# Will this change to a Trainium2 kernel pass its check?

The kernel runs 3 model parts in a row (nemotron, olmoe, olmo) on the 8 cores of one Trainium2 chip. It is written with Tile and Bass and kept as a source tree under src/, which a build step joins into one file. The check builds it, runs it in the instruction-level simulator with the race detector on, and compares the outputs with a reference. The source before the change passes.

## The change

~~~diff
--- a/src/common/stages.py
+++ b/src/common/stages.py
@@ -8,6 +8,7 @@
     "e.attend",
     "e.rows",
     "e.share",
+    "e.late",
     "e.overflow",
     "e.gather",
     "e.expand",
--- a/src/nemotron/down.py
+++ b/src/nemotron/down.py
@@ -56,6 +56,7 @@
         move_out(L, k, by_columns(L.part_right)[:, k], ps[:], L.rstd_rows[:, 0:1])
     scatter_rows(L, L.parts_right[:], L.part_right[:])
 def send_below(L):
+    below(L, (2,))
     flat = lambda tile: tile[:].rearrange("p q c -> p (q c)")
     L.xchg.scatter(flat(L.parts_below), flat(L.part_below), "R (h S a) f -> S (R h a) f", sizes={"h": 2})
 
--- a/src/nemotron/finish.py
+++ b/src/nemotron/finish.py
@@ -62,6 +62,9 @@
         open_sums(nc, [ps], lambda _: [(dense(L.sel_below[h]), x2[:, at(h, q)]) for h in range(2)])
         add_parts(L, ps, dense(rowsel), L.parts_below, L.parts_below[:, q])
         move_out(L, q, below[:, q], ps[:], L.c_own[0:TR, 2:3])
+    L.rest = right, below
+def send_rest(L):
+    right, below = L.rest
     pieces = [(lambda r: L.right[TR * r : TR * (r + 1), :], right[:])]
     for h in range(2):
         rows, first = slice(LATE * h, LATE * (h + 1)), lambda r: L.below[LATE * r : LATE * (r + 1), :]
--- a/src/nemotron/plan.py
+++ b/src/nemotron/plan.py
@@ -14,11 +14,11 @@
     "tail": Span(SIDE + 24 * KIB, 8 * KIB, "n.project", "n.finish"),
     "part": Span(MID + 54 * KIB, 9216, "n.down", "n.finish"),
     "recv": Span(R3, 4096, "n.down", "n.finish"),
-    "recv_late": Span(R2 + 6144, 5120, "n.down", "e.share"),
-    "x2_rows": Span(R2, 6144, "n.project", "e.share"),
+    "recv_late": Span(R2 + 6144, 5120, "n.down", "e.late"),
+    "x2_rows": Span(R2, 6144, "n.project", "e.late"),
     "x_rows": Span(MID + 8 * KIB, 4096, "n.finish", "n.finish"),
-    "late_rows": Span(SIDE, 5120, "e.share", "e.share"),
-    "keep": Span(R1, 4096, "n.start", "e.share"),
+    "late_rows": Span(R3 + 4096, 5120, "e.late", "e.finish"),
+    "keep": Span(R1, 4096, "n.start", "e.late"),
 }
 BANKS = {
     "warm": 7, "warm_x": 6, "warm_mix": 2, "warm_x2": 6,
--- a/src/olmoe/attend.py
+++ b/src/olmoe/attend.py
@@ -7,13 +7,13 @@
 from src.olmoe.config import D, DC, HD, HL, KT, NEG, SCORE_SCALE, T
 from src.olmoe.loads import load_rest
 def make_room(L):
-    L.st_every = L.sb.shared.tile([N_CORES, 2 * T], F32, "st_every")
+    L.st_every = L.sb.make.tile([N_CORES, 2 * T], F32, "st_every")
     return (L.st_every,)
-def start(L):
+def attend(L):
     load_rest(L)
     transpose_x(L)
     input_rms(L)
-def attend(L):
+    keep_warm(L, 3)
     L.ps_qk, L.ps_v = L.ps("qk", [T, 2, DC]), L.ps("v", [T, DC])
     L.st = L.sb.work.tile([T, 2], F32, "st")
     project(L, L.ps_qk[:, 0], "w_q")
@@ -22,7 +22,6 @@
     row_sum(L, 1)
     rotation_tables(L)
     send_row_sums(L)
-    L.xchg.settle("sum")
     rotate(L)
     project(L, L.ps_v[:], "w_v")
     value_rows(L)
--- a/src/olmoe/finish.py
+++ b/src/olmoe/finish.py
@@ -7,7 +7,7 @@
     L.full = [[L.sb.full.tile([T, DT], BF16, f"full{t}{m}") for m in range(TEAM)] for t in range(2)]
     halves = [t for team in L.full for t in team]
     for t in halves:
-        L.nc.gpsimd.memset(t[:], 0.0)
+        L.nc.vector.memset(t[:], 0.0)
     return L.hid_all, *halves
 def finish(L, x_next):
     L.xchg.hand_on(x_next, slice(0, NEXT_T), L.y[0:NEXT_T, :].unsqueeze(1))
--- a/src/olmoe/plan.py
+++ b/src/olmoe/plan.py
@@ -12,7 +12,8 @@
     "work": Span(MID + 32 * KIB, 20 * KIB, "e.attend", "e.rows"),
     "part": Span(SIDE + 10 * KIB, 4096, "e.rows", "e.rows"),
     "x2_rows": Span(SIDE + 14 * KIB, 4096, "e.share", "e.share"),
-    "shared": Span(R3, 9216, "e.attend", "e.gather"),
+    "x2": Span(R3, 4096, "e.attend", "e.gather"),
+    "parts": Span(R3 + 4096, 4096, "e.attend", "e.share"),
     "hid_all": Span(SIDE + 8 * KIB, 4 * KIB, "e.gather", "e.down"),
     "full": Span(SIDE + 12 * KIB, 8 * KIB, "e.gather", "o.start"),
     "junk": Span(R4, 4096, "e.gather", "e.gather"),
--- a/src/olmoe/rows.py
+++ b/src/olmoe/rows.py
@@ -7,12 +7,13 @@
 from src.olmoe.routing import assign_slots, count_tokens, slots_on_partitions, spread_gates
 TRANSFERS = 2
 def make_room(L):
-    L.parts = L.sb.shared.tile([128, D], BF16, "parts")
-    L.x2 = L.sb.shared.tile([T, D], BF16, "x2")
+    L.parts = L.sb.parts.tile([128, D], BF16, "parts")
+    L.x2 = L.sb.x2.tile([T, D], BF16, "x2")
     return L.parts, L.x2
 def rows(L):
     L.stream.load("e_gate_1", half_loads(L, 1, "w_gate"))
     send_partial_rows(L)
+    L.xchg.settle("sum")
     spread_gates(L)
     spread_expert_gain(L)
     assign_slots(L)
--- a/src/schedule.py
+++ b/src/schedule.py
@@ -30,6 +30,7 @@
 from src.olmoe.overflow import overflow
 from src.olmoe.plan import BANKS as E_BANKS
 from src.olmoe.rows import TRANSFERS, make_room, rows, share
+WARM_X = 8
 WARM_X2 = 10
 WARM_K = 5
 def run(p):
@@ -57,7 +58,8 @@
     e_prepare.finish_constants(e)
     n_finish.fill_selectors(n)
     e.x = e.sb.x.tile([NEXT_T, NEXT_D], BF16, "e_x")
-    with n.xchg.block("sum", (*n_down.make_room(n), e.x), n_down.TRANSFERS, own_sends=True):
+    room = (*n_down.make_room(n), e.x, *e_attend.make_room(e))
+    with n.xchg.block("sum", room, n_down.TRANSFERS + 1, own_sends=True):
         n_down.send_next(n)
         n_finish.own_centers(n, e.ownsel)
         enter("n.finish")
@@ -67,29 +69,27 @@
         e_loads.load_ahead(e, n.xchg.sent(e.x))
         e_prepare.spread_input_gain(e)
         n_down.right(n)
+        n_down.send_below(n)
+        keep_warm(e, WARM_X)
         enter("e.attend")
-        e_attend.start(e)
-        n_down.below(n, (2,))
-        n_down.send_below(n)
+        e_attend.attend(e)
 def olmoe(enter, n, e, o):
-    enter("e.attend")
-    with e.xchg.block("row_sums", e_attend.make_room(e), 1, own_sends=True):
-        e_attend.attend(e)
     n_finish.store_next(n, e.x)
     enter("e.rows")
-    with e.xchg.block("rows", (*make_room(e), *n_finish.make_late_room(n)), TRANSFERS + n_finish.TRANSFERS, own_sends=True):
+    with e.xchg.block("rows", make_room(e), TRANSFERS, own_sends=True):
         rows(e)
         enter("e.share")
         share(e)
+        enter("e.late")
         n_finish.sum_rest(n, e.rowsel)
-        e.xchg.settle("row_sums")
         e.xchg.settle("rows")
     enter("e.overflow")
     overflow(e)
     keep_warm(e, WARM_X2)
     enter("e.gather")
     o.x_halves = o.sb.x_halves.tile([B, 2 * D], BF16, "x_halves")
-    with e.xchg.block("hidden", (*e_finish.make_room(e), o.x_halves), e_finish.TRANSFERS, own_sends=True):
+    room = (*e_finish.make_room(e), o.x_halves, *n_finish.make_late_room(n))
+    with e.xchg.block("hidden", room, e_finish.TRANSFERS + n_finish.TRANSFERS, own_sends=True):
         e_gather(e)
         enter("e.expand")
         e_expand(e)
@@ -101,6 +101,7 @@
         enter("e.finish")
         o_loads.load_values(o)
         e_finish.finish(e, o.x_halves)
+        n_finish.send_rest(n)
         e.xchg.settle("hidden")
         early_keys(o)
 def olmo(enter, n, e, o, p):
~~~

## Review

The change moves the row_sums block into the sum block and shifts late_rows, st_every and parts in memory. Which files does src/ hold, so that the exchange, the plans and the schedule can be opened?

~~~text
$ wc -l src/*
     1 src/NAME
   206 src/build.py
    15 src/common/activations.py
    76 src/common/arena.py
    20 src/common/base.py
    61 src/common/collect.py
    46 src/common/constants.py
    60 src/common/exchange.py
    41 src/common/layer.py
    32 src/common/norms.py
    42 src/common/order.py
    58 src/common/pe.py
    29 src/common/routes.py
    10 src/common/softmax.py
    22 src/common/stages.py
    54 src/common/stream.py
    20 src/common/token_rows.py
    17 src/main.py
   157 src/nemotron/attend.py
    22 src/nemotron/config.py
    60 src/nemotron/down.py
    77 src/nemotron/finish.py
    14 src/nemotron/gathered.py
    62 src/nemotron/loads.py
   121 src/nemotron/norm1.py
    46 src/nemotron/norm2.py
    30 src/nemotron/plan.py
    60 src/nemotron/project.py
    71 src/nemotron/qkv.py
    53 src/nemotron/start.py
    56 src/nemotron/up.py
    41 src/olmo/config.py
    71 src/olmo/finish.py
    53 src/olmo/loads.py
    66 src/olmo/mlp.py
    26 src/olmo/plan.py
    58 src/olmo/prepare.py
    60 src/olmo/project.py
    68 src/olmo/qkv.py
    35 src/olmo/scores.py
    59 src/olmo/values.py
   120 src/olmoe/attend.py
    30 src/olmoe/config.py
    60 src/olmoe/down.py
    80 src/olmoe/experts.py
    23 src/olmoe/finish.py
    31 src/olmoe/loads.py
    54 src/olmoe/overflow.py
    38 src/olmoe/plan.py
    52 src/olmoe/prepare.py
    59 src/olmoe/routing.py
    41 src/olmoe/rows.py
   127 src/schedule.py
  2891 total
~~~

The listing gave 2891 lines of source, with the exchange in src/common/exchange.py at 60 lines. How do block, settle, sent, hand_on and scatter set semaphores, counts and waits, since the change alters block counts and moves settle calls?

~~~text
$ cat -n src/common/exchange.py | sed -n '1,60p'
1	from contextlib import contextmanager
2	from src.common.base import GROUPS, N_CORES
3	from src.common.collect import PointToPoint
4	from src.common.order import let_go
5	SLOTS = "R p f -> S p R f"
6	STACK = "R a f -> S (R a) f"
7	SLICES = "R p S f -> S p R f"
8	COLUMNS = "R p (S f) -> S p R f"
9	TOKEN_ROWS = "R (S a) f -> S (R a) f"
10	def whole(tile):
11	    return tile[(slice(None),) * len(tile.shape)]
12	class Exchange(PointToPoint):
13	    def __init__(self, tc):
14	        self.tc, self.nc = tc, tc.nc
15	        self.cc, self.slots = None, []
16	        self.sends = {}
17	        self.landed = []
18	        self.own, self.sources = None, []
19	        self.unsettled = {}
20	    @contextmanager
21	    def block(self, name, outs, transfers, own_sends=False):
22	        with self.tc.collective(
23	            replica_groups=GROUPS, sems=transfers + own_sends, shared_outs=[whole(t) for t in outs], stream=name
24	        ) as self.cc:
25	            self.slots, self.landed = list(self.cc.sems), list(outs)
26	            self.own, self.sources = self.slots.pop() if own_sends else None, []
27	            if own_sends:
28	                self.unsettled[name] = self.cc, self.own, self.sources
29	            yield self
30	        assert not self.slots, f"{name}: {len(self.slots)} semaphores too many"
31	        self.cc = None
32	    def settle(self, name):
33	        cc, own, sources = self.unsettled.pop(name)
34	        total = len(sources) * self.nc.gpsimd.remote_dma_broadcast_local_sem_inc
35	        cc.wait_inc(own, total, acquire_for_writing=sources, block_collective=True)
36	    def slot(self):
37	        return self.slots.pop(0)
38	    def _broadcast(self, dst, src, **pattern):
39	        sem = self.slot()
40	        inc = self.cc.remote_dma_broadcast_einops(
41	            dst, src, remote_sem=sem, **pattern, **({"local_sem": self.own} if self.own else {})
42	        )
43	        self.sources.append(src)
44	        self.sends.setdefault(dst.tensor.name, []).append(self.cc.last_trigger)
45	        return self.cc.wait_inc(sem, inc, acquire=[dst])
46	    def gather(self, dst, src, pattern=SLOTS):
47	        return self._broadcast(dst, src, repeat=pattern)
48	    def scatter(self, dst, src, pattern=SLICES, sizes=None):
49	        return self._broadcast(dst, src, rearrange=pattern, sizes=sizes)
50	    def hand_on(self, x, rows, src):
51	        columns = x[rows].rearrange("t (g r f) -> t g r f", g=src.shape[1], r=N_CORES)
52	        return self.gather(columns, src, "R p g f -> S p g R f")
53	    def received(self, inst, tile):
54	        for send in self.sent(tile):
55	            let_go(self.tc, inst, send, "the receive semaphore covers the send to oneself")
56	        return inst
57	    def reader(self, tile):
58	        return lambda inst: self.received(inst, tile)
59	    def sent(self, tile):
60	        return self.sends[tile[:].tensor.name]
~~~

block takes transfers plus one own semaphore, and settle waits on own for the number of sources times an increment, with block_collective set. How does schedule.py order the sum, row_sums, rows and hidden blocks before the change?

~~~text
$ cat -n src/schedule.py | sed -n '30,109p'
30	from src.olmoe.overflow import overflow
31	from src.olmoe.plan import BANKS as E_BANKS
32	from src.olmoe.rows import TRANSFERS, make_room, rows, share
33	WARM_X2 = 10
34	WARM_K = 5
35	def run(p):
36	    n = Layer(p, "nemotron", p.outs[0], N_BANKS, warm_cols=128)
37	    e = Layer(p, "olmoe", p.outs[1], E_BANKS)
38	    o = Layer(p, "olmo", p.outs[2], O_BANKS)
39	    nemotron(p.arena.enter, n, e)
40	    olmoe(p.arena.enter, n, e, o)
41	    olmo(p.arena.enter, n, e, o, p)
42	def nemotron(enter, n, e):
43	    enter("n.start")
44	    n_start(n)
45	    enter("n.attend")
46	    n_attend(n)
47	    enter("n.project")
48	    sent = n_project(n)
49	    enter("n.up")
50	    n_loads.load_third(n, [sent])
51	    n.c.fill_rest()
52	    e_prepare.load_small_inputs(e)
53	    e_prepare.make_constants(e)
54	    n_finish.make_selectors(n)
55	    n_expand(n)
56	    enter("n.down")
57	    e_prepare.finish_constants(e)
58	    n_finish.fill_selectors(n)
59	    e.x = e.sb.x.tile([NEXT_T, NEXT_D], BF16, "e_x")
60	    with n.xchg.block("sum", (*n_down.make_room(n), e.x), n_down.TRANSFERS, own_sends=True):
61	        n_down.send_next(n)
62	        n_finish.own_centers(n, e.ownsel)
63	        enter("n.finish")
64	        n_down.below(n, (0, 1))
65	        n_finish.open_next(n)
66	        n_finish.sum_next(n, e.x, e.rowsel)
67	        e_loads.load_ahead(e, n.xchg.sent(e.x))
68	        e_prepare.spread_input_gain(e)
69	        n_down.right(n)
70	        enter("e.attend")
71	        e_attend.start(e)
72	        n_down.below(n, (2,))
73	        n_down.send_below(n)
74	def olmoe(enter, n, e, o):
75	    enter("e.attend")
76	    with e.xchg.block("row_sums", e_attend.make_room(e), 1, own_sends=True):
77	        e_attend.attend(e)
78	    n_finish.store_next(n, e.x)
79	    enter("e.rows")
80	    with e.xchg.block("rows", (*make_room(e), *n_finish.make_late_room(n)), TRANSFERS + n_finish.TRANSFERS, own_sends=True):
81	        rows(e)
82	        enter("e.share")
83	        share(e)
84	        n_finish.sum_rest(n, e.rowsel)
85	        e.xchg.settle("row_sums")
86	        e.xchg.settle("rows")
87	    enter("e.overflow")
88	    overflow(e)
89	    keep_warm(e, WARM_X2)
90	    enter("e.gather")
91	    o.x_halves = o.sb.x_halves.tile([B, 2 * D], BF16, "x_halves")
92	    with e.xchg.block("hidden", (*e_finish.make_room(e), o.x_halves), e_finish.TRANSFERS, own_sends=True):
93	        e_gather(e)
94	        enter("e.expand")
95	        e_expand(e)
96	        o_prepare.load_small_inputs(o)
97	        o_prepare.make_constants(o)
98	        enter("e.down")
99	        o_loads.load_keys(o)
100	        e_down(e)
101	        enter("e.finish")
102	        o_loads.load_values(o)
103	        e_finish.finish(e, o.x_halves)
104	        e.xchg.settle("hidden")
105	        early_keys(o)
106	def olmo(enter, n, e, o, p):
107	    enter("o.start")
108	    with o.xchg.block("olmo", o_qkv.make_room(o), o_finish.TRANSFERS, own_sends=True):
109	        o_qkv.take_x(o)
~~~

The old code settled sum inside attend and row_sums inside the rows block; now st_every is allocated from sb.make at stage n.down. In src/olmoe/plan.py, at which offsets and for which stages do the spans lie?

~~~text
$ cat -n src/olmoe/plan.py | sed -n '1,38p'
1	from src.common.arena import LOW, MID, R1, R2, R3, R4, R5, R6, SIDE, Span
2	from src.common.base import KIB
3	AREAS = {
4	    "w_qkv": Span(SIDE, 24 * KIB, "n.down", "e.attend"),
5	    "w_o": Span(SIDE + 24 * KIB, 8 * KIB, "e.attend", "e.rows"),
6	    "half_0": Span(LOW, 64 * KIB, "n.down", "e.gather"),
7	    "gate_1": Span(MID, 32 * KIB, "e.rows", "e.expand"),
8	    "up_1": Span(MID + 32 * KIB, 32 * KIB, "e.share", "e.expand"),
9	    "w_down": Span(LOW, 64 * KIB, "e.expand", "e.down"),
10	    "x": Span(R4, 4096, "n.down", "e.share"),
11	    "x_work": Span(MID, 8 * KIB, "e.attend", "e.attend"),
12	    "work": Span(MID + 32 * KIB, 20 * KIB, "e.attend", "e.rows"),
13	    "part": Span(SIDE + 10 * KIB, 4096, "e.rows", "e.rows"),
14	    "x2_rows": Span(SIDE + 14 * KIB, 4096, "e.share", "e.share"),
15	    "shared": Span(R3, 9216, "e.attend", "e.gather"),
16	    "hid_all": Span(SIDE + 8 * KIB, 4 * KIB, "e.gather", "e.down"),
17	    "full": Span(SIDE + 12 * KIB, 8 * KIB, "e.gather", "o.start"),
18	    "junk": Span(R4, 4096, "e.gather", "e.gather"),
19	    "late": Span(R2, 11 * KIB, "e.gather", "e.finish"),
20	    "y": Span(R2 + 11 * KIB, 1024, "e.down", "o.start"),
21	    "last": Span(SIDE + 20 * KIB, 2 * KIB, "e.down", "e.down"),
22	    "out": Span(R1, 4096, "e.finish", "o.start"),
23	    "over_weights": Span(SIDE, 32 * KIB, "e.overflow", "e.overflow"),
24	    "over": Span(R2, 12 * KIB, "e.overflow", "e.overflow"),
25	    "rows": Span(R4 + 4096, 5120, "n.up", "e.rows"),
26	    "make": Span(R6, 5984, "n.up", "e.share"),
27	    "const": Span(R5, 5632, "n.up", "e.finish"),
28	}
29	ATTENTION = ("ga", "xT", "g", "r", "st", "qkT", "s", "rn", "pT", "m")
30	ROWS = ("part", "gates", "gm", "slot", "put", "count", "x2")
31	EXPERTS = ("scales", "hidT", "last_rows", "by_token", "dn")
32	BANKS = {
33	    "warm": 7,
34	    "qk": 5, "v": 6, "turns": (0, 1, 2, 3, 4), **dict.fromkeys(ATTENTION + ROWS, "turns"),
35	    "over": (0, 1, 2, 3, 4), "over_out": 5,
36	    "gather": (1, 2, 3, 4), "gate": 0, "up": 5, "last": (6, 1),
37	    "tail": (2, 3, 4, 0, 1), **dict.fromkeys(EXPERTS, "tail"), "y": (5, 6),
38	}
~~~

Some neighbours in memory of olmoe's plan lie in the other plan that the change edits. In src/nemotron/plan.py, which spans does nemotron hold, and until which stage?

~~~text
$ cat -n src/nemotron/plan.py | sed -n '1,30p'
1	from src.common.arena import LOW, MID, R1, R2, R3, SIDE, Span
2	from src.common.base import KIB
3	AREAS = {
4	    "w_up": Span(LOW, 54 * KIB, "n.start", "n.up"),
5	    "w_qkv": Span(SIDE, 30 * KIB, "n.start", "n.attend"),
6	    "w_o": Span(R3, 18 * KIB, "n.start", "n.project"),
7	    "w_down": Span(MID, 54 * KIB, "n.up", "n.down"),
8	    "x": Span(R2, 12 * KIB, "n.start", "n.attend"),
9	    "u": Span(LOW + 54 * KIB, 9984, "n.attend", "n.attend"),
10	    "work": Span(MID, 54 * KIB, "n.start", "n.project"),
11	    "mix_all": Span(MID + 54 * KIB, 9216, "n.attend", "n.project"),
12	    "x2_all": Span(LOW + 54 * KIB, 9216, "n.project", "n.up"),
13	    "norm2": Span(SIDE, 16 * KIB, "n.project", "n.up"),
14	    "tail": Span(SIDE + 24 * KIB, 8 * KIB, "n.project", "n.finish"),
15	    "part": Span(MID + 54 * KIB, 9216, "n.down", "n.finish"),
16	    "recv": Span(R3, 4096, "n.down", "n.finish"),
17	    "recv_late": Span(R2 + 6144, 5120, "n.down", "e.share"),
18	    "x2_rows": Span(R2, 6144, "n.project", "e.share"),
19	    "x_rows": Span(MID + 8 * KIB, 4096, "n.finish", "n.finish"),
20	    "late_rows": Span(SIDE, 5120, "e.share", "e.share"),
21	    "keep": Span(R1, 4096, "n.start", "e.share"),
22	}
23	BANKS = {
24	    "warm": 7, "warm_x": 6, "warm_mix": 2, "warm_x2": 6,
25	    "c_row": 6, "xT": (0, 1, 2, 3, 4, 5, 6), "b_a": 7, "tabs": 3, "rstd": 3, "rep": (0, 4),
26	    "kk": 7, "z": (5, 6, 4), "zv": 2, "kr": 2, "vp": 3, "gt": (1, 7, 3, 3),
27	    "s": (1, 0, 7), "pT": (1, 0, 7), "o": (5, 6, 3), "cb": 4,
28	    "gb2": 3, "x2": (3, 4, 6), "sums": 5, "x2_rows": (7, 0), "tot": 7,
29	    "up": (0, 1, 2, 5, 6), "down": (3, 4, 7, 6, 0, 1, 2, 5, 7), "c_own": 4, "sum": (4, 7, 6, 0), "late_sum": (5, 6, 7),
30	}
~~~

The change splits sum_rest in src/nemotron/finish.py into sum_rest and send_rest and moves late_rows. Which tiles does that file allocate from late_rows and keep, and in what order does it read and send them?

~~~text
$ cat -n src/nemotron/finish.py | sed -n '1,77p'
1	from src.common.base import ACT, ALU, BF16, F32, N_CORES
2	from src.common.constants import clear
3	from src.common.pe import accumulate
4	from src.common.routes import store_on_rank0
5	from src.common.token_rows import SPREAD, STEP, TR, add_parts, by_columns, dense, flat, gather_rows, open_sums
6	from src.nemotron.config import D, NEXT_D, NEXT_T, T
7	from src.nemotron.down import below_columns
8	LATE = (T - NEXT_T) // N_CORES
9	TRANSFERS = 2
10	def make_selectors(L):
11	    nc, keep = L.nc, L.sb.keep.tile
12	    rows = TR + LATE
13	    L.sel_next, *L.sel_below = (keep([rows, TR, STEP], BF16, f"sel_{k}") for k in ("next", "below0", "below1"))
14	    L.own_late = keep([T - NEXT_T, TR, STEP], BF16, "own_late")
15	    clear(nc, L.sel_next, *L.sel_below, L.own_late)
16	def fill_selectors(L):
17	    nc, ident = L.nc, L.c.ident
18	    nc.vector.tensor_copy(L.sel_next[:, :, 0], ident[0 : TR + LATE, 0:TR])
19	    for h, sel in enumerate(L.sel_below):
20	        nc.vector.tensor_copy(sel[:, LATE * h : LATE * (h + 1), 0], ident[0 : TR + LATE, TR : TR + LATE])
21	        own = L.own.part(ident, LATE)[0 : T - NEXT_T]
22	        nc.scalar.copy(out=L.own_late[:, LATE * h : LATE * (h + 1), 0:1], in_=own.unsqueeze(2))
23	def own_centers(L, own):
24	    ps = L.ps("c_own", [SPREAD, 3])
25	    late = dense(L.own_late), L.c_tok[0 : T - NEXT_T, 1:2]
26	    for k, pair in enumerate(((flat(own), L.c_tok[:, 0:1]), (dense(own), L.c_tok[:, 0:1]), late)):
27	        out = ps[0 : pair[0].shape[1], k : k + 1]
28	        accumulate(L.nc, out, [pair], start=k == 0, skip_group_check=True)
29	    L.c_own = L.sb.keep.tile([SPREAD, 3], F32, "c_own")
30	    L.nc.vector.tensor_copy(L.c_own[:, 0:1], ps[:, 0:1])
31	    L.nc.vector.tensor_copy(L.c_own[0:TR, 1:3], ps[0:TR, 1:3])
32	def move_out(L, k, out, ps, center):
33	    if k % 2:
34	        L.nc.scalar.activation(out=out, in_=ps, func=ACT.Identity, bias=center)
35	    else:
36	        L.nc.vector.tensor_scalar(out=out, in0=ps, scalar1=center, scalar2=None, op0=ALU.add)
37	def open_next(L):
38	    L.next_banks = [L.ps("sum", [SPREAD, 512]) for _ in range(4)]
39	    open_sums(L.nc, L.next_banks, lambda n: [(flat(L.sel_next), by_columns(L.x2_rows)[:, n])])
40	def sum_next(L, x_next, rowsel):
41	    rows = L.sb.x_rows.tile([SPREAD, NEXT_D], BF16, "x_rows")
42	    for n, ps in enumerate(L.next_banks):
43	        add_parts(L, ps, flat(rowsel), L.parts, by_columns(L.parts)[:, n])
44	        move_out(L, n, by_columns(rows)[:, n], ps[:], L.c_own[:, 0:1])
45	    gather_rows(L, x_next[:], rows)
46	def make_late_room(L):
47	    L.right = L.nc.dram_tensor("n_right", [NEXT_T, D - NEXT_D], BF16)
48	    L.below = L.nc.dram_tensor("n_below", [T - NEXT_T, D], BF16)
49	    return L.right, L.below
50	def sum_rest(L, rowsel):
51	    nc, x2 = L.nc, by_columns(L.x2_rows)
52	    right = L.sb.late_rows.tile([TR, 1024], BF16, "right_rows")
53	    below = L.sb.late_rows.tile([TR, 3, 512], BF16, "below_rows")
54	    at = lambda h, q: below_columns(h, q) // 512
55	    for q in range(2):
56	        ps = L.ps("late_sum", [TR, 512])
57	        open_sums(nc, [ps], lambda _: [(dense(L.sel_next), x2[:, at(q, 2)])])
58	        add_parts(L, ps, dense(rowsel), L.parts_right, by_columns(L.parts_right)[:, q])
59	        move_out(L, q, by_columns(right)[:, q], ps[:], L.c_own[0:TR, 1:2])
60	    for q in range(3):
61	        ps = L.ps("late_sum", [TR, 512])
62	        open_sums(nc, [ps], lambda _: [(dense(L.sel_below[h]), x2[:, at(h, q)]) for h in range(2)])
63	        add_parts(L, ps, dense(rowsel), L.parts_below, L.parts_below[:, q])
64	        move_out(L, q, below[:, q], ps[:], L.c_own[0:TR, 2:3])
65	    pieces = [(lambda r: L.right[TR * r : TR * (r + 1), :], right[:])]
66	    for h in range(2):
67	        rows, first = slice(LATE * h, LATE * (h + 1)), lambda r: L.below[LATE * r : LATE * (r + 1), :]
68	        place = lambda r, h=h: first(r)[:, 1024 * h : 1024 * (h + 1)]
69	        pieces.append((place, below[rows, 0:2].rearrange("p q c -> p (q c)")))
70	        place = lambda r, h=h: first(r)[:, NEXT_D + 512 * h : NEXT_D + 512 * (h + 1)]
71	        pieces.append((place, below[rows, 2]))
72	    L.xchg.collect(pieces, (L.right, L.below), local=True)
73	def store_next(L, x_next):
74	    store_on_rank0(L.tc, [(L.out[0:NEXT_T, 0:NEXT_D], x_next[:])])
75	def store_rest(L):
76	    moves = [(L.out[0:NEXT_T, NEXT_D:D], L.right[:, :]), (L.out[NEXT_T:T, :], L.below[:, :])]
77	    store_on_rank0(L.tc, moves)
~~~

x_rows lies at MID plus 8 KIB and gate_1 covers MID to MID plus 32 KIB from e.rows, so the gate load may meet a sum source before settle. Which statements of src/olmoe/rows.py, rows and share, come before the new settle of sum?

~~~text
$ cat -n src/olmoe/rows.py | sed -n '1,41p'
1	from src.common.base import BF16
2	from src.common.pe import accumulate, copy_by, in_banks, keep_warm
3	from src.common.token_rows import SPREAD, add_parts, by_columns, flat, gather_rows, open_sums, scatter_rows
4	from src.olmoe.config import D, HL, T
5	from src.olmoe.loads import half_loads
6	from src.olmoe.prepare import spread_expert_gain
7	from src.olmoe.routing import assign_slots, count_tokens, slots_on_partitions, spread_gates
8	TRANSFERS = 2
9	def make_room(L):
10	    L.parts = L.sb.shared.tile([128, D], BF16, "parts")
11	    L.x2 = L.sb.shared.tile([T, D], BF16, "x2")
12	    return L.parts, L.x2
13	def rows(L):
14	    L.stream.load("e_gate_1", half_loads(L, 1, "w_gate"))
15	    send_partial_rows(L)
16	    spread_gates(L)
17	    spread_expert_gain(L)
18	    assign_slots(L)
19	    slots_on_partitions(L)
20	    count_tokens(L)
21	def share(L):
22	    L.stream.load("e_up_1", half_loads(L, 1, "w_up"))
23	    x = by_columns(L.x)
24	    banks = [L.ps("x2", [SPREAD, 512]) for _ in range(4)]
25	    open_sums(L.nc, banks, lambda n: [(flat(L.ownsel), x[:, n])])
26	    keep_warm(L, 14)
27	    send_residual_rows(L, banks)
28	def send_partial_rows(L):
29	    part = L.sb.part.tile([T, D], BF16, "part")
30	    def columns(ps, n):
31	        cols = slice(512 * n, 512 * (n + 1))
32	        accumulate(L.nc, ps, ((L.mixT[:, h], L.w["w_o"][h][:, cols]) for h in range(HL)))
33	    in_banks(L, "part", by_columns(part), 1, columns)
34	    scatter_rows(L, L.parts[:], part[:])
35	def send_residual_rows(L, banks):
36	    rows = L.sb.x2_rows.tile([SPREAD, D], BF16, "x2_rows")
37	    parts, out = by_columns(L.parts), by_columns(rows)
38	    for n, ps in enumerate(banks):
39	        add_parts(L, ps, flat(L.rowsel), L.parts, parts[:, n])
40	        copy_by(L.nc, n)(out=out[:, n], in_=ps[:])
41	    gather_rows(L, L.x2[:], rows)
~~~

send_rest ends in xchg.collect with local set, defined through PointToPoint in src/common/collect.py. How many semaphores does collect take from slots, and which waits or sources does it add?

~~~text
$ cat -n src/common/collect.py | sed -n '1,61p'
1	import concourse.bass as bass
2	from src.common.base import N_CORES
3	from src.common.routes import PORTS, arms, engines_between, port_rows, route_to
4	def _dst(arm, rank, ap, sem):
5	    pid, rid, _ = route_to(arm, rank)
6	    return bass.Dst(ap, rid=rid, pnc=pid, write_sem=sem.sem)
7	def _ports_by_engine(reach):
8	    for engine in range(PORTS):
9	        if reach >> engine & 1:
10	            yield engine, (engine,) if reach == 0xFFFF else (engine, engine ^ 4)
11	class PointToPoint:
12	    def collect(self, pieces, whole, engines=0xFFFF, in_place=False, local=False):
13	        sem, own = self.slot(), self.slot() if local else None
14	        masks = [engines_between(r, 0) & engines for r in range(N_CORES)]
15	        if in_place:
16	            masks[0] = 0
17	        for arm, rank in arms(self.tc):
18	            pid, rid, _ = route_to(arm, 0)
19	            for place, src in pieces if masks[rank] else ():
20	                self.cc.remote_dma(
21	                    place(rank), src, remote_sem=sem, local_sem=own, pid=pid, routing_id=rid,
22	                    dma_engine_mask=masks[rank],
23	                )
24	            if rank == 0:
25	                total = len(pieces) * sum(m.bit_count() for m in masks)
26	                self.cc.wait_inc(sem, total, acquire=[tile[(slice(None),) * len(tile.shape)] for tile in whole])
27	            if local and masks[rank]:
28	                self.cc.wait_inc(
29	                    own, len(pieces) * masks[rank].bit_count(), acquire_for_writing=[src for _, src in pieces],
30	                    block_collective=True,
31	                )
32	    def collect_by_ports(self, place, src, groups):
33	        sems = [self.slot() for _ in groups]
34	        for arm, rank in arms(self.tc):
35	            for sem, ranks in zip(sems, groups):
36	                if rank and rank in ranks:
37	                    self._send_by_ports(arm, 0, place(rank), src, sem)
38	                elif not rank:
39	                    total = sum(engines_between(r, 0).bit_count() for r in ranks)
40	                    self.cc.wait_inc(sem, total, acquire=[place(r)[:] for r in ranks])
41	    def _send_by_ports(self, arm, rank, out, in_, sem):
42	        transfers = []
43	        for engine, ports in _ports_by_engine(route_to(arm, rank)[2]):
44	            rows = [p for port in ports for p in port_rows(port)]
45	            pieces = [([in_[p]], [_dst(arm, rank, out[p], sem)]) for p in rows]
46	            transfers.append(bass.RemoteDMATransfer(dma_engine_mask=1 << engine, pieces=pieces))
47	        self.cc.remote_dma_fused(transfers)
48	    def to_team(self, out, src, size, spared=4):
49	        sem = self.slot()
50	        for arm, rank in arms(self.tc):
51	            me, pieces = rank % size, [[] for _ in range(PORTS)]
52	            for port in range(PORTS):
53	                for n in range(1, size):
54	                    m = (n + me) % size
55	                    for h, p in enumerate(port_rows(port)):
56	                        engine = port if port >= spared else port + 2 * spared + spared * h
57	                        pieces[engine].append(([src[p]], [_dst(arm, rank - me + m, out[p, me], sem)]))
58	            self.cc.remote_dma_fused(
59	                [bass.RemoteDMATransfer(dma_engine_mask=1 << e, pieces=pieces[e]) for e in range(spared, PORTS)]
60	            )
61	            self.cc.wait_inc(sem, (PORTS - spared) * (size - 1), acquire=[out[:]])
~~~

collect takes two slots when local is set, which matches TRANSFERS of 2 in finish.py. x_rows is filled by sum_next and handed to gather_rows. Is the gather_rows of src/common/token_rows.py an exchange send whose source AP is x_rows?

~~~text
$ cat -n src/common/token_rows.py | sed -n '1,20p'
1	from src.common.exchange import STACK, TOKEN_ROWS
2	from src.common.pe import accumulate
3	TR = 16
4	STEP = 7
5	SPREAD = TR * STEP
6	def by_columns(tile):
7	    return tile[:].rearrange("p (n c) -> p n c", c=512)
8	def flat(selector):
9	    return selector[:].rearrange("p a i -> p (a i)")
10	def dense(selector):
11	    return selector[:, :, 0]
12	def scatter_rows(L, parts, part):
13	    L.xchg.scatter(parts, part, TOKEN_ROWS)
14	def gather_rows(L, out, rows):
15	    L.xchg.gather(out, rows[0:SPREAD:STEP], STACK)
16	def open_sums(nc, banks, pairs):
17	    for n, ps in enumerate(banks):
18	        accumulate(nc, ps[:], pairs(n), stop=False)
19	def add_parts(L, ps, selector, parts, column):
20	    accumulate(L.nc, ps[:], [(selector, column)], start=False, each=L.xchg.reader(parts))
~~~

settle names x_rows after the gate load is traced over the same bytes. Where in docs/ is a tile with an explicit offset, its release or its use after a newer tile over the same bytes described?

~~~text
$ grep -rnE 'offset=|overlap|release[sd]?\b.*tile|tile.*release|local_sem' docs
(library or docs, not printed)
~~~

The docs grep pointed to docs/trainium-docs/programming-models/02-tile.md lines 48 to 65, on tiles at offsets, where a first write waits for earlier tiles. What happens there to users of an older tile that are traced after the newer tile's first write?

~~~text
$ cat -n docs/trainium-docs/programming-models/02-tile.md | sed -n '44,92p'
(library or docs, not printed)
~~~

By 02-tile.md line 48, gate_1's first write waits for the last use of x_rows, which likely includes the later settle; that line does not say whether a settle counts as a use. late_rows now lies at R3 plus 4096 up to e.finish, where a span of the third layer could also be placed. Which spans of src/olmo/plan.py start at or before e.finish and at which offsets?

~~~text
$ cat -n src/olmo/plan.py | sed -n '1,26p'
1	from src.common.arena import LOW, MID, R2, R3, R4, R5, R6, SIDE, Span
2	from src.common.base import KIB
3	AREAS = {
4	    "w_qkv": Span(MID, 24 * KIB, "e.down", "o.attend"),
5	    "keys": Span(MID + 24 * KIB, 48 * KIB, "e.down", "o.attend"),
6	    "values": Span(LOW, 48 * KIB, "e.finish", "o.values"),
7	    "w_o": Span(MID, 8 * KIB, "o.values", "o.project"),
8	    "gate_up": Span(MID + 8 * KIB, 64 * KIB, "o.values", "o.mlp"),
9	    "w_down": Span(LOW, 32 * KIB, "o.project", "o.mlp"),
10	    "shared": Span(R3, 9216, "o.start", "o.finish"),
11	    "shared_late": Span(R2, 6176, "o.start", "o.finish"),
12	    "x_halves": Span(SIDE + 22 * KIB, 8 * KIB, "e.gather", "o.start"),
13	    "x": Span(R2 + 6176, 4096, "o.start", "o.mlp"),
14	    "work": Span(R5, 5632, "o.start", "o.values"),
15	    "weights": Span(LOW + 48 * KIB, 16 * KIB, "o.values", "o.values"),
16	    "mlp": Span(SIDE + 8 * KIB, 24 * KIB, "o.project", "o.finish"),
17	    "rows": Span(LOW + 32 * KIB, 10 * KIB, "o.mlp", "o.finish"),
18	    "const": Span(R4, 9216, "e.expand", "o.finish"),
19	    "small": Span(R6, 5984, "e.expand", "o.finish"),
20	}
21	SHORT = ("xt", "v", "t", "kt", "et", "mixt", "mt", "hidt", "warm")
22	LONG = ("qk", "ss", "col", "rot", "s", "mix", "den", "gain", "y", "x1", "gu", "z", "sum")
23	BANKS = {
24	    "short": (0, 1, 2), **dict.fromkeys(SHORT, "short"),
25	    "long": (3, 4, 5, 6, 7), **dict.fromkeys(LONG, "long"),
26	}
~~~

olmo's shared span at R3 starts only at o.start. Does the changed kernel pass the check?

## Verdict

1. The change merges row_sums into sum, settles sum inside rows, moves st_every, and delays the late send into hidden.
2. x_rows (MID+8 KIB, 4096 bytes) is a sum source under gate_1 (MID, 32 KIB). The old settle preceded the gate load; now rows.py line 14 traces the load first, so this weighs most. 02-tile.md line 48 says that a tile placed with offset= gets its first write only after the last use of every tile that was written before it on the same bytes; settle names x_rows in acquire_for_writing (exchange.py 35), so the load likely waits for it. That settle counts as a use is inferred. No line read makes settle need the gate load, so no cycle was found.
3. Counts: sum has n_down.TRANSFERS + 1 transfers plus own; settle multiplies by the length of sources. Hidden takes over the 2 transfers of finish.py, and collect takes two slots when local.
4. late_rows (R3+4096 to R3+9216) follows parts, ending e.share, and lies above x2 (R3 to R3+4096); olmo's shared starts at o.start. collect's executed wait names its sources (collect.py 28-30).
5. sum and rows settle before overflow, so those sends are not open across it.
Outcome: passes.

Forecast: passes.

## The check

~~~text
tile_stack_nemotron_olmoe_olmo_b.py: 51 modules, 2744 lines
Relative error of output 0 in the simulator: 6.171e-03
Relative error of output 1 in the simulator: 7.142e-03
Relative error of output 2 in the simulator: 8.684e-03
1 passed
~~~

## What the pass rests on

The check printed one pass with three relative errors below 1e-02, so the bare verdict holds, though not its reason. The guard to test is the naming of x_rows in settle. What do the docs say on how the race detector treats the source reads of a remote send with a local semaphore?

~~~text
$ grep -rnE '[Rr]ace detector.*(send|remote|RDMA|local_sem|source)|RaceCondition' docs
(library or docs, not printed)
~~~

The send's source reads and their completion may also be modelled in the library. Where in lib/ does code or a stub speak of a race on a remote send's source?

~~~text
$ grep -rnE 'RaceCondition|race detector.*(source|send|remote)|reads? (of )?(its|their|the) sources?.*race' lib/concourse
(library or docs, not printed)
~~~

A second guard might hide the removal: which sends, waits and copies name x_rows, gather_rows or share_sums over the whole of src/, and in which order do they add to the sources of sum?

~~~text
$ grep -rnE 'x_rows|gather_rows|scatter_rows|share_sums|xchg\.(scatter|gather|hand_on)|sources' src
src/nemotron/down.py:3:from src.common.token_rows import by_columns, scatter_rows
src/nemotron/down.py:42:    scatter_rows(L, L.parts[:], part[:])
src/nemotron/down.py:57:    scatter_rows(L, L.parts_right[:], L.part_right[:])
src/nemotron/down.py:61:    L.xchg.scatter(flat(L.parts_below), flat(L.part_below), "R (h S a) f -> S (R h a) f", sizes={"h": 2})
src/nemotron/project.py:51:    L.xchg.gather(L.part[:], hilo[:], "R p a f -> S (R p) a f")
src/nemotron/project.py:60:        L.xchg.scatter(L.x2_rows[rows], mine[:], "R (S a) f -> S a (R f)")
src/nemotron/plan.py:19:    "x_rows": Span(MID + 8 * KIB, 4096, "n.finish", "n.finish"),
src/nemotron/gathered.py:14:        L.xchg.gather(self.tile[:].rearrange("p r n t -> p r (n t)"), mine[:].rearrange("p n t -> p (n t)"))
src/nemotron/finish.py:5:from src.common.token_rows import SPREAD, STEP, TR, add_parts, by_columns, dense, flat, gather_rows, open_sums
src/nemotron/finish.py:41:    rows = L.sb.x_rows.tile([SPREAD, NEXT_D], BF16, "x_rows")
src/nemotron/finish.py:45:    gather_rows(L, x_next[:], rows)
src/common/token_rows.py:12:def scatter_rows(L, parts, part):
src/common/token_rows.py:13:    L.xchg.scatter(parts, part, TOKEN_ROWS)
src/common/token_rows.py:14:def gather_rows(L, out, rows):
src/common/token_rows.py:15:    L.xchg.gather(out, rows[0:SPREAD:STEP], STACK)
src/common/exchange.py:18:        self.own, self.sources = None, []
src/common/exchange.py:26:            self.own, self.sources = self.slots.pop() if own_sends else None, []
src/common/exchange.py:28:                self.unsettled[name] = self.cc, self.own, self.sources
src/common/exchange.py:33:        cc, own, sources = self.unsettled.pop(name)
src/common/exchange.py:34:        total = len(sources) * self.nc.gpsimd.remote_dma_broadcast_local_sem_inc
src/common/exchange.py:35:        cc.wait_inc(own, total, acquire_for_writing=sources, block_collective=True)
src/common/exchange.py:43:        self.sources.append(src)
src/common/norms.py:13:def share_sums(L, every, ps, area, copy):
src/common/norms.py:16:    L.xchg.gather(every[:], mine[:], STACK)
src/olmoe/overflow.py:47:            L.xchg.gather(every[:], hidT[:].rearrange("p k t -> p (k t)"))
src/olmoe/rows.py:3:from src.common.token_rows import SPREAD, add_parts, by_columns, flat, gather_rows, open_sums, scatter_rows
src/olmoe/rows.py:35:    scatter_rows(L, L.parts[:], part[:])
src/olmoe/rows.py:42:    gather_rows(L, L.x2[:], rows)
src/olmoe/finish.py:13:    L.xchg.hand_on(x_next, slice(0, NEXT_T), L.y[0:NEXT_T, :].unsqueeze(1))
src/olmoe/attend.py:2:from src.common.norms import inverse_rms, inverse_sqrt, share_sums, square_sum, times, totals_along, totals_down
src/olmoe/attend.py:63:    share_sums(L, L.st_every, ps[:].rearrange("o i t -> o (i t)"), L.sb.make, L.nc.scalar.copy)
src/olmo/values.py:59:    L.xchg.gather(L.a_all[:], L.a_mine[:], SLOTS)
src/olmo/mlp.py:29:    L.xchg.scatter(L.z_all[:], L.z_mine[:], COLUMNS)
src/olmo/project.py:38:    L.xchg.gather(L.b_all[:], L.b_mine[:])
src/olmo/qkv.py:3:from src.common.norms import inverse_sqrt, share_sums, totals_along
src/olmo/qkv.py:36:    L.ss_mine = share_sums(L, L.ss_all, ps_ss[:].rearrange("o t b -> o (t b)"), L.sb.work, nc.vector.tensor_copy)
~~~

The docs search showed nothing on the detector's treatment of source reads; the src search gave the sends by file, and the changed schedule.py traces those of sum in the order part, x_rows, part_right, part_below, then the row sums of share_sums. The library search pointed to lib/concourse/race_detector.pyi line 141, on completion that is not proved. What does the stub say of a remote send there?

~~~text
$ cat -n lib/concourse/race_detector.pyi | sed -n '75,154p'
(library or docs, not printed)
~~~

The stub did not show by itself when the source read counts as finished. The patch removes x_rows, the second of sum's five sources, from the buffers that settle holds, and leaves the executed count alone. Does the gate load then race with the send?

The settle of sum names x_rows in acquire_for_writing. The changed rows traces the gate_1 load before that settle, and gate_1 covers the bytes of x_rows at MID plus 8 KIB. As the send's completion goes to a local semaphore, Tile itself tracks nothing of it, so the naming likely is what delays the load until the send has read its source. Without it the load likely follows only the waits of the send and the readers of other old tiles there, and may overwrite rows still being sent: a RaceCondition at run time.

~~~diff
--- a/src/common/exchange.py
+++ b/src/common/exchange.py
@@ -32,7 +32,8 @@
     def settle(self, name):
         cc, own, sources = self.unsettled.pop(name)
         total = len(sources) * self.nc.gpsimd.remote_dma_broadcast_local_sem_inc
-        cc.wait_inc(own, total, acquire_for_writing=sources, block_collective=True)
+        held = sources[:1] + sources[2:] if name == "sum" else sources
+        cc.wait_inc(own, total, acquire_for_writing=held, block_collective=True)
     def slot(self):
         return self.slots.pop(0)
     def _broadcast(self, dst, src, **pattern):
~~~

The build should succeed; in the run the race detector likely raises a RaceCondition between the gate_1 DMA write at MID plus 8 KIB and the read of x_rows by the sum broadcast, on one or more workers.

~~~text
tile_stack_nemotron_olmoe_olmo_b.py: 51 modules, 2745 lines
E   concourse.bass_interp.WorkerRaceCondition: Worker process crashed during simulation: 1 (exit code 1), 2 (exit code 1), 3 (exit code 1), 4 (exit code 1), 5 (exit code 1), 6 (exit code 1), 7 (exit code 1), 8 (exit code 1)
E   Worker 1 raised bass_rust.RaceCondition: Single-core race (core 0)
E   WRITE(w_gate1_1_0_2097) without proper synchronization with prior op READ(x_rows_1767) that updates collective_4_88 to 48, but this WRITE only waited on collective_4_88 >= 16. The prior op reads the source of core 0's remote-DMA group 11: 7 of 8 directions arrived; core 0 semaphore 115: arrival value 18, this WRITE is ordered after 32; core 2 semaphore 115: arrival value 22, this WRITE is ordered after 16; core 1 semaphore 115: arrival value 22, this WRITE is ordered after 16; core 6 semaphore 115: arrival value 22, this WRITE is ordered after 16; core 5 semaphore 115: arrival value 20, this WRITE is ordered after 16; core 3 semaphore 115: arrival value 22, this WRITE is ordered after 16; core 4 semaphore 115: arrival value 22, this WRITE is ordered after 16 (semaphore values counted in increments since the start of the program). The current op is SDMA packets on HWDGE queue of SP (qSPDynamicHW) engines 0,1,2,3,4,5,6,7,8,9,10,11,12,13,14,15 (#51 on engine 0).
E   Prior Instruction I-1776 :  PL RemoteDMABroadcastHostgenTriggerAnt wait:S[Activation_88]>=68 out=[dt.bfloat16@e_x_1649_set:[[2048, 128], [1, 2048]]] in=[dt.bfloat16@x_rows_1767_set:[[14336, 16], [1, 2048]]] contiguous_bytes=4096 remote_sem=115 remote_sem_name=collective_0_88 local_sem_update=SyncUpdate(sync_type='semaphore', id=119, ant_name='collective_4_88', update_mode='sem-add-imm', update_value=16, update_reg=None) src_stride_d=0 src_stride_i=1835008 src_stride_j=0 dst_stride_s=4194304 dst_stride_i=262144 dst_stride_j=0 dim_i=16 dim_j=1 dst_shared=False cce=0 cce_dtype=0 replica_group_size=8 port_peer_only=False  layer=timed_kernel
E   Current Instruction I-2103 :  SP DMACopy wait:S[lane0]>=96 out=[dt.bfloat16@w_gate1_1_0_2097_set:[[4096, 128], [1, 4096]]] in=[dt.bfloat16@olmoe_w_gate_set+1572864:[[4096, 128], [1, 4096]]] queue=qSPDynamicHW mode=Copy oob_is_err=True cce_op=AluOpType.bypass single_packet=False ant_dge_precooked=True  update:S[lane0]+=16 layer=timed_kernel
E   Prior READ AP: PhysicalAccessPattern(ap=[[14336, 16], [1, 2048]], offset=0, dtype=dt.bfloat16, dynamic_ap_info=None, memref='x_rows_1767', memsetref='x_rows_1767_set', shape_register=None, bass_ap=None)
E   Current WRITE AP: PhysicalAccessPattern(ap=[[4096, 128], [1, 4096]], offset=0, dtype=dt.bfloat16, dynamic_ap_info=None, memref='w_gate1_1_0_2097', memsetref='w_gate1_1_0_2097_set', shape_register=None, bass_ap=None)
E   Shadow view of prior READ:1366
E   Shadow view of current WRITE:1626
E   Prior Instruction Traceback:
E     File "test_sim_stack_nemotron_olmoe_olmo_b.py", line 1161, in test_tile_stack_nemotron_olmoe_olmo_b
E       _rtest()
E     File "test_sim_stack_nemotron_olmoe_olmo_b.py", line 867, in test_tile_stack_nemotron_olmoe_olmo_b
E       _ret = tile_stack_nemotron_olmoe_olmo_b_kernel(tc, ins, outs)
E     File "src/main.py:17, in tile_stack_nemotron_olmoe_olmo_b_kernel
E       schedule__run(common_layer__Program(tc, arena, ins, outs))
E     File "src/schedule.py:40, in schedule__run
E       schedule__nemotron(p.arena.enter, n, e)
E     File "src/schedule.py:68, in schedule__nemotron
E       nemotron_finish__sum_next(n, e.x, e.rowsel)
E     File "src/nemotron/finish.py:45, in nemotron_finish__sum_next
E       common_token_rows__gather_rows(L, x_next[:], rows)
E     File "src/common/token_rows.py:15, in common_token_rows__gather_rows
E       L.xchg.gather(out, rows[0:common_token_rows__SPREAD:common_token_rows__STEP], common_exchange__STACK)
E     File "src/common/exchange.py:48, in gather
E       return self._broadcast(dst, src, repeat=pattern)
E     File "src/common/exchange.py:41, in _broadcast
E       inc = self.cc.remote_dma_broadcast_einops(
E     File "concourse/tile.py", line 989, in remote_dma_broadcast_einops
E     File "concourse/bass.py", line 830, in remote_dma_broadcast_einops
E   Current Instruction Traceback:
E     File "test_sim_stack_nemotron_olmoe_olmo_b.py", line 1161, in test_tile_stack_nemotron_olmoe_olmo_b
E       _rtest()
E     File "test_sim_stack_nemotron_olmoe_olmo_b.py", line 867, in test_tile_stack_nemotron_olmoe_olmo_b
E       _ret = tile_stack_nemotron_olmoe_olmo_b_kernel(tc, ins, outs)
E     File "src/main.py:17, in tile_stack_nemotron_olmoe_olmo_b_kernel
E       schedule__run(common_layer__Program(tc, arena, ins, outs))
E     File "src/schedule.py:41, in schedule__run
...
E     File "src/common/stream.py:12, in start
E       return queue.dma_start(out=self.tile[:] if self.part is None else self.part, in_=self.source, **kw)
E   caused by RuntimeError: in instruction I-2103: OpDebugInfo(OpDebugInfoData { op_name: None, tensorizer_id: None, filename: Some("tile_stack_nemotron_olmoe_olmo_b.py"), lineno: Some(381), bass_funcname: Some("common_stream__Load.start"), kernel_name: Some("test_tile_stack_nemotron_olmoe_olmo_b:timed_kernel"), 
E   (The other workers' errors are in this exception's `raised`, and on stderr.)
1 failed
~~~

## Why

In src/olmoe/rows.py the gate_1 load is now traced before the settle of sum, although gate_1 covers the bytes of x_rows, which a sum broadcast reads. The settle in src/common/exchange.py names x_rows in acquire_for_writing, and this name keeps the load behind that read: with x_rows alone left out and the executed count unchanged, the check failed. Worker 1's RaceCondition set the write of w_gate1_1_0 on SP's queue against the read of x_rows: the write waited only for collective_4_88 >= 16, while the send updates it to 48. The runs do not isolate the moved late_rows, st_every or the larger hidden block.

In these runs the gate load over x_rows passed with a settle that named x_rows, traced before it in the old source and after it in the new, and raced once the later settle lacked that name.

Read before the verdict: src/common/exchange.py:1-60, src/schedule.py:30-109, src/olmoe/plan.py:1-38, src/nemotron/plan.py:1-30, src/nemotron/finish.py:1-77, src/olmoe/rows.py:1-41, src/common/collect.py:1-61, src/common/token_rows.py:1-20, docs/trainium-docs/programming-models/02-tile.md:44-92, src/olmo/plan.py:1-26.
